# Will this change to a Trainium2 kernel pass its check?

The kernel runs 3 model parts in a row (sana, mpt1b, qwenmoe) on the 8 cores of one Trainium2 chip. It is written with Tile and Bass and kept as a source tree under src/, which a build step joins into one file. The check builds it, runs it in the instruction-level simulator with the race detector on, and compares the outputs with a reference. The source before the change passes.

## The change

~~~diff
--- a/src/common/matmul.py
+++ b/src/common/matmul.py
@@ -2,5 +2,6 @@
     end = len(lhs) - 1
     for t, l in enumerate(lhs):
         for out, w in outs:
-            kn.nc.tensor.matmul(out, lhsT=l, rhs=w[t], start=first and t == 0, stop=last and t == end)
+            one = kn.nc.tensor.matmul(out, lhsT=l, rhs=w[t], start=first and t == 0, stop=last and t == end)
+    return one
 
--- /dev/null
+++ b/src/common/order.py
@@ -0,0 +1,5 @@
+from concourse import mybir
+WAIT = mybir.DependencyInfo(mybir.DependencyClass.Sync, mybir.DependencyReason.DATA)
+def hold(kn, engine, event, reason):
+    kn.tc.add_manual_dep(engine.nop().ins, event.ins.name, WAIT, reason=reason)
+
--- a/src/common/stream.py
+++ b/src/common/stream.py
@@ -1,12 +1,13 @@
 from src.common.base import BF16, P
+from src.common.order import hold
 RING = 12
-DESCRIPTOR = 2048
+DESCRIPTOR = 1024
 def cut(src):
     run = 2 * src.shape[-1]
     return {"max_dma_last_dim": DESCRIPTOR} if run > DESCRIPTOR and run % DESCRIPTOR == 0 else {}
 class Stream:
     def __init__(self, kn):
-        self.tc, self.nc, self.turn = kn.tc, kn.nc, 0
+        self.kn, self.tc, self.nc, self.turn = kn, kn.tc, kn.nc, 0
         self.ring = [kn.tc.alloc_semaphore(f"stream{i}") for i in range(RING)]
     def load(self, pieces, queue=None):
         queue = queue or self.nc.sync
@@ -20,6 +21,8 @@
                 for sem, (_, loads) in zip(sems, group):
                     for dst, src in loads:
                         queue.dma_start(out=dst, in_=src, **cut(src)).then_inc(sem, 16)
+    def hold(self, event):
+        hold(self.kn, self.nc.sync, event, "loads keep clear of the exchange")
 class Weights:
     def __init__(self, kn, name, cuts, columns):
         self.cuts, self.tiles = list(zip(cuts, cuts[1:])), []
--- a/src/mpt1b/mlp.py
+++ b/src/mpt1b/mlp.py
@@ -8,7 +8,7 @@
     w, h, r = kn["mpt_up"], kn.tile("m_hid", [P, UP], BF16), kn["m_rstd", ("m_x2", s)][:]
     lhs = [kn["g1"][:, s, k, :] for k in range(KT)]
     for i, a in enumerate(halves):
-        accumulate(kn, lhs, [(a[:], [w[k][:, i * HALF : (i + 1) * HALF] for k in range(KT)])])
+        kn.kept["event", "m_up", s] = accumulate(kn, lhs, [(a[:], [w[k][:, i * HALF : (i + 1) * HALF] for k in range(KT)])])
         kn.nc.scalar.activation(out=h[:, i * HALF : (i + 1) * HALF], in_=a[:], func=ACTF.Gelu_apprx_tanh, scale=r)
     return h
 def turn_hidden(kn, s, h):
--- a/src/mpt1b/oproj.py
+++ b/src/mpt1b/oproj.py
@@ -7,7 +7,7 @@
 def project(kn, s):
     acc = kn.psum("acc", [P, COLS], F32)
     w = kn["mpt1b_o"]
-    accumulate(kn, [kn["g0"][:, s, k, :] for k in range(KT)], [(acc[:], [w[k] for k in range(KT)])])
+    kn.kept["event", "m_o", s] = accumulate(kn, [kn["g0"][:, s, k, :] for k in range(KT)], [(acc[:], [w[k] for k in range(KT)])])
     x2 = kn["m_x2"][:, s, :]
     kn.nc.vector.tensor_tensor(out=x2, in0=kn["x3"][:, s, 0:COLS], in1=acc[:], op=ALU.add)
     norm.send_stats(kn, ("m_x2", s), x2)
--- a/src/mpt1b/plan.py
+++ b/src/mpt1b/plan.py
@@ -3,8 +3,8 @@
     "mpt1b_q": ("r3", 0, 1), "mpt1b_k": ("r3", ROWS, 1), "mpt1b_v": ("r3", 2 * ROWS, 1), "mpt1b_o": ("r4", 0, 1),
     "mpt_up": ("r1", 0, 1), "mpt_down": ("r2", 0, 1),
     "m_qk": ("b", 0, 2), "m_v": ("b", 2048, 1), "m_kt": ("b", 3584, 1), "m_qt": ("b", 5120, 3), "m_p": ("b", 6656, 4), "m_pt": ("b", 9728, 2),
-    "m_hid": ("b", 0, 2), "m_hid_t": ("b", 4096, 2), "m_part": ("a", 0, 2),
-    "m_x2": ("c", 0, 1), "y1": ("c", 4480, 3), "m_rows": ("c", 6720, 2), "m_cols": ("c", 7744, 5),
+    "m_hid": ("b", 0, 2), "m_hid_t": ("b", 4096, 2), "m_part": ("r4", 0, 2),
+    "m_x2": ("c", 0, 1), "y1": ("b", 9728, 3), "m_rows": ("c", 6720, 2), "m_cols": ("c", 7744, 5),
     "slope": ("con", 1952, 1), "slope_row": ("con", 1984, 1), "place": ("con", 2496, 1),
     "m_max": ("con", 3264, 4), "m_sum": ("con", 3392, 4), "m_rstd": ("con", 3520, 6), "gains": ("d", 1152, 1),
 }
--- a/src/mpt1b/qkv.py
+++ b/src/mpt1b/qkv.py
@@ -9,7 +9,7 @@
     accs = [kn.psum("acc", [P, COLS], F32) for _ in range(3)]
     r = kn["m_rstd", ("x3", s)][:]
     weights = [[kn[f"mpt1b_{n}"][k] for k in range(KT)] for n in "qkv"]
-    accumulate(kn, [kn["g1"][:, s, k, :] for k in range(KT)], [(a[:], w) for a, w in zip(accs, weights)])
+    kn.kept["event", "m_qkv", s] = accumulate(kn, [kn["g1"][:, s, k, :] for k in range(KT)], [(a[:], w) for a, w in zip(accs, weights)])
     qk = kn.tile("m_qk", [P, 2 * COLS], BF16)
     kn.nc.vector.tensor_scalar(out=qk[:, 0:COLS], in0=accs[0][:], scalar1=r, scalar2=SCALE, op0=ALU.mult, op1=ALU.mult)
     kn.evac.scale(qk[:, COLS:], accs[1][:], r, "act")
--- a/src/qwenmoe/plan.py
+++ b/src/qwenmoe/plan.py
@@ -1,6 +1,6 @@
 ROWS = 16 * 256 * 2
 PLACES = {
-    "qwenmoe_q": ("r3", 0, 1), "qwenmoe_k": ("r3", ROWS, 1), "qwenmoe_v": ("r3", 2 * ROWS, 1), "q_wo": ("r4", 0, 1),
+    "qwenmoe_q": ("r3", 0, 1), "qwenmoe_k": ("r3", ROWS, 1), "qwenmoe_v": ("r3", 2 * ROWS, 1), "q_wo": ("r1", 0, 1),
     "key_t": ("kt", 0, 1), "k_raw": ("a", 0, 4), "values": ("x", 0, 1), "q_ht": ("st", 2112, 1),
     "q_bias": ("b", 8192, 1), "q_cos": ("d", 0, 1), "q_sin": ("d", 256, 1), "q_p": ("con", 1984, 1), "sum_tmp": ("con", 768, 1), "eye16": ("con", 768, 1),
 }
--- a/src/sana/plan.py
+++ b/src/sana/plan.py
@@ -7,6 +7,6 @@
     "sana_qt": ("b", 5120, 2), "state": ("b", 6656, 1), "key_sum": ("b", 7424, 1), "den": ("b", 7456, 2), "scaled": ("b", 7520, 1),
     "xn": ("c", 0, 2), "res": ("c", 0, 1), "x3": ("c", 4480, 1),
     "rows0": ("c", 6720, 1), "rows1": ("c", 7488, 1), "rows2": ("c", 8256, 1), "rows3": ("c", 9024, 1), "rows4": ("c", 9792, 1),
-    "sana_g_m": ("d", 0, 1), "sana_b_m": ("d", 576, 1), "x_own": ("r3", 0, 1), "b_o": ("r3", 2240, 1),
+    "sana_g_m": ("d", 0, 1), "sana_b_m": ("d", 576, 1), "x_own": ("kt", 0, 1), "b_o": ("kt", 2240, 1),
 }
 
--- a/src/schedule.py
+++ b/src/schedule.py
@@ -28,7 +28,6 @@
     load(loads.up(kn))
     for prepare in (state.prepare, down.prepare, keys.prepare, attend.prepare, kn.const.attention):
         prepare(kn)
-    load(keys.load(kn, i) for i in range(4))
     load(loads.down(kn))
     load(norms.gain_loads(kn) + attend.slope_loads(kn))
     load(mpt_loads.qkv(kn))
@@ -48,28 +47,18 @@
     mix.send_mix(kn, 2, mixes[2])
     mixes[3] = mix.mix(kn, 3, qkv.turn_queries(kn, qs[3]))
     mix.send_mix(kn, 3, mixes[3])
-    keys.turn(kn, 0, "act")
-    keys.turn(kn, 1, "dve")
-    keys.turn(kn, 2, "act")
-    keys.turn(kn, 3, "dve")
-    kn.stream.load(keys.load(kn, i) for i in range(4, 8))
-    kn.stream.load(mpt_loads.output(kn))
-    kn.stream.load(mpt_loads.up(kn))
     oproj.project_out(kn, 0)
     oproj.project_out(kn, 1)
     oproj.project_out(kn, 2)
     up.send_normal(kn, 0, up.second_norm(kn, 0))
     oproj.project_out(kn, 3)
     up.send_normal(kn, 1, up.second_norm(kn, 1))
-    keys.turn(kn, 4, "act")
     up.send_normal(kn, 2, up.second_norm(kn, 2))
-    keys.turn(kn, 5, "dve")
     up.send_normal(kn, 3, up.second_norm(kn, 3))
     hs = {0: up.up(kn, 0)}
     for s in range(1, 4):
         hs[s] = up.up(kn, s)
         up.send_hidden(kn, s - 1, hs[s - 1])
-    keys.turn(kn, 6, "act")
     up.send_hidden(kn, 3, hs[3])
     down.down(kn, 0)
     down.down(kn, 1)
@@ -77,17 +66,16 @@
     norms.send_normal(kn, "h1", 0, norms.first(kn, 0))
     down.down(kn, 3)
     norms.send_normal(kn, "h1", 1, norms.first(kn, 1))
-    keys.turn(kn, 7, "act")
     norms.send_normal(kn, "h1", 2, norms.first(kn, 2))
-    for s in range(4):
-        down.send_rows(kn, s)
-        down.store(kn, s)
 def mpt1b(kn):
     mpt_qkv.prepare(kn)
     mpt_oproj.prepare(kn)
     qk, ps = {}, {}
     qk[0] = mpt_qkv.project(kn, 0)
     attend.slope_rows(kn)
+    kn.stream.hold(kn["event", "m_qkv", 0])
+    kn.stream.load(mpt_loads.output(kn))
+    kn.stream.load(mpt_loads.up(kn))
     for s in range(3):
         if s < 2:
             qk[s + 1] = mpt_qkv.project(kn, s + 1)
@@ -96,18 +84,26 @@
         if s:
             attend.send_mix(kn, s - 1, ps[s - 1])
     attend.send_mix(kn, 2, ps[2])
+    for s in range(3):
+        mpt_oproj.project(kn, s)
+    for s in range(3):
+        norms.send_normal(kn, "m_h2", s, norms.second(kn, s))
+    hs = {0: mpt_mlp.up(kn, 0)}
+    kn.stream.hold(kn["event", "m_up", 0])
     kn.stream.load(mpt_loads.down(kn))
-    kn.stream.load(q_loads.values(kn))
+    kn.stream.load(keys.load(kn, i) for i in range(4))
+    hs[1] = mpt_mlp.up(kn, 1)
+    for s in range(4):
+        down.send_rows(kn, s)
+        down.store(kn, s)
+    mpt_mlp.turn_hidden(kn, 0, hs[0])
+    mpt_mlp.down(kn, 0)
+    for i, engine in enumerate(("act", "dve", "act", "dve")):
+        keys.turn(kn, i, engine)
+    kn.stream.load(keys.load(kn, i) for i in range(4, 8))
     kn.stream.load(q_loads.small(kn))
     kn.stream.load(q_loads.qkv(kn))
-    for s in range(3):
-        mpt_oproj.project(kn, s)
-    kn.stream.load(q_loads.output(kn))
-    for s in range(3):
-        norms.send_normal(kn, "m_h2", s, norms.second(kn, s))
-    hs = {0: mpt_mlp.up(kn, 0), 1: mpt_mlp.up(kn, 1)}
-    mpt_mlp.turn_hidden(kn, 0, hs[0])
-    mpt_mlp.down(kn, 0)
+    kn.stream.load(q_loads.values(kn))
     mpt_mlp.turn_hidden(kn, 1, hs[1])
     mpt_mlp.down(kn, 1)
     out.reduce(kn, 0)
@@ -116,10 +112,13 @@
     return hs[2]
 def last(kn, hidden):
     q_qkv.project(kn)
+    kn.stream.load(q_loads.output(kn))
     mpt_mlp.turn_hidden(kn, 2, hidden)
     q_qkv.rotate(kn)
     q_attend.new_score(kn)
     mpt_mlp.down(kn, 2)
+    for i, engine in enumerate(("act", "dve", "act", "dve")):
+        keys.turn(kn, 4 + i, engine)
     q_qkv.masked(kn)
     out.reduce(kn, 1)
     for s in range(2):
~~~

## Review

The diff moves loads, key turns and the store calls around src/schedule.py, and it moves q_wo, x_own, b_o, m_part and y1 to other regions. Starting from the schedule hunks: in what order do the unchanged and changed calls stand in src/schedule.py before the change?

~~~text
$ cat -n src/schedule.py | sed -n '1,80p'
1	from src.common import vectors
2	from src.mpt1b import attend, norms, out
3	from src.mpt1b import loads as mpt_loads
4	from src.mpt1b import mlp as mpt_mlp
5	from src.mpt1b import oproj as mpt_oproj
6	from src.mpt1b import qkv as mpt_qkv
7	from src.qwenmoe import attend as q_attend
8	from src.qwenmoe import keys
9	from src.qwenmoe import loads as q_loads
10	from src.qwenmoe import norm as q_norm
11	from src.qwenmoe import oproj as q_oproj
12	from src.qwenmoe import qkv as q_qkv
13	from src.sana import down, ln1, loads, mix, oproj, qkv, state, up
14	def head(kn):
15	    load = kn.stream.load
16	    load([ln1.load(kn, 0), ln1.vector_loads(kn), ln1.load(kn, 1), ln1.load(kn, 2), ln1.load(kn, 3)], kn.nc.scalar)
17	    load(loads.heads(kn, "kv", (0, 4, 8, 12, 17)))
18	    load(loads.heads(kn, "q", (0, 8, 17)))
19	    xs = [ln1.normal(kn, s) for s in range(2)]
20	    vectors.turn(kn, "ln1_vec", kn["vec_rows"])
21	    for prepare in (ln1.bias_rows, qkv.prepare):
22	        prepare(kn)
23	    later = []
24	    qkv.keys_values(kn, (0, 1), xs, ("act",), [lambda: later.append(ln1.normal(kn, 2)), lambda: later.append(ln1.normal(kn, 3))])
25	    load(oproj.residual_loads(kn))
26	    load(loads.output(kn))
27	    load(up.vector_loads(kn))
28	    load(loads.up(kn))
29	    for prepare in (state.prepare, down.prepare, keys.prepare, attend.prepare, kn.const.attention):
30	        prepare(kn)
31	    load(keys.load(kn, i) for i in range(4))
32	    load(loads.down(kn))
33	    load(norms.gain_loads(kn) + attend.slope_loads(kn))
34	    load(mpt_loads.qkv(kn))
35	    qkv.keys_values(kn, (2, 3), later, ("act", "dve"))
36	def sana(kn):
37	    qs, mixes = {}, {}
38	    qkv.prepare_rows(kn)
39	    oproj.residual(kn)
40	    qs[0] = qkv.queries(kn, 0)
41	    state.collect(kn)
42	    kn.const.sequences(kn)
43	    for s in range(1, 4):
44	        qs[s] = qkv.queries(kn, s)
45	        if s > 1:
46	            mix.send_mix(kn, s - 2, mixes[s - 2])
47	        mixes[s - 1] = mix.mix(kn, s - 1, qkv.turn_queries(kn, qs[s - 1]))
48	    mix.send_mix(kn, 2, mixes[2])
49	    mixes[3] = mix.mix(kn, 3, qkv.turn_queries(kn, qs[3]))
50	    mix.send_mix(kn, 3, mixes[3])
51	    keys.turn(kn, 0, "act")
52	    keys.turn(kn, 1, "dve")
53	    keys.turn(kn, 2, "act")
54	    keys.turn(kn, 3, "dve")
55	    kn.stream.load(keys.load(kn, i) for i in range(4, 8))
56	    kn.stream.load(mpt_loads.output(kn))
57	    kn.stream.load(mpt_loads.up(kn))
58	    oproj.project_out(kn, 0)
59	    oproj.project_out(kn, 1)
60	    oproj.project_out(kn, 2)
61	    up.send_normal(kn, 0, up.second_norm(kn, 0))
62	    oproj.project_out(kn, 3)
63	    up.send_normal(kn, 1, up.second_norm(kn, 1))
64	    keys.turn(kn, 4, "act")
65	    up.send_normal(kn, 2, up.second_norm(kn, 2))
66	    keys.turn(kn, 5, "dve")
67	    up.send_normal(kn, 3, up.second_norm(kn, 3))
68	    hs = {0: up.up(kn, 0)}
69	    for s in range(1, 4):
70	        hs[s] = up.up(kn, s)
71	        up.send_hidden(kn, s - 1, hs[s - 1])
72	    keys.turn(kn, 6, "act")
73	    up.send_hidden(kn, 3, hs[3])
74	    down.down(kn, 0)
75	    down.down(kn, 1)
76	    down.down(kn, 2)
77	    norms.send_normal(kn, "h1", 0, norms.first(kn, 0))
78	    down.down(kn, 3)
79	    norms.send_normal(kn, "h1", 1, norms.first(kn, 1))
80	    keys.turn(kn, 7, "act")
~~~

Those lines give the old order: keys.load at line 31 stood before oproj.residual at line 39, and keys.turn at lines 51-54 and 64-80. With x_own and b_o moved onto "kt", from the plan hunks: which region, offset and buffer count does every placed tile have in src/?

~~~text
$ grep -rnE '\("(a|b|c|d|r1|r2|r3|r4|kt|x|st|con)", |PLACES|"kt"|REGIONS|region' src
src/mpt1b/plan.py:2:PLACES = {
src/mpt1b/plan.py:3:    "mpt1b_q": ("r3", 0, 1), "mpt1b_k": ("r3", ROWS, 1), "mpt1b_v": ("r3", 2 * ROWS, 1), "mpt1b_o": ("r4", 0, 1),
src/mpt1b/plan.py:4:    "mpt_up": ("r1", 0, 1), "mpt_down": ("r2", 0, 1),
src/mpt1b/plan.py:5:    "m_qk": ("b", 0, 2), "m_v": ("b", 2048, 1), "m_kt": ("b", 3584, 1), "m_qt": ("b", 5120, 3), "m_p": ("b", 6656, 4), "m_pt": ("b", 9728, 2),
src/mpt1b/plan.py:6:    "m_hid": ("b", 0, 2), "m_hid_t": ("b", 4096, 2), "m_part": ("a", 0, 2),
src/mpt1b/plan.py:7:    "m_x2": ("c", 0, 1), "y1": ("c", 4480, 3), "m_rows": ("c", 6720, 2), "m_cols": ("c", 7744, 5),
src/mpt1b/plan.py:8:    "slope": ("con", 1952, 1), "slope_row": ("con", 1984, 1), "place": ("con", 2496, 1),
src/mpt1b/plan.py:9:    "m_max": ("con", 3264, 4), "m_sum": ("con", 3392, 4), "m_rstd": ("con", 3520, 6), "gains": ("d", 1152, 1),
src/main.py:19:        kn = Kernel(tc, ins, outs, Arena(tc, stack, memory.REGIONS, memory.PLACES, memory.BANKS))
src/main.py:24:            kn.kept["x", s] = kn.arena.tile("x", [P, 2240], BF16, part=s, at=4480 * s)
src/main.py:27:        kn.ex = Exchange(kn, stack, SETS, [kn[t][:] for t in ("g0", "g1", "stats", "q_ht", ("x", 0), ("x", 1), ("x", 2), ("x", 3))])
src/qwenmoe/plan.py:2:PLACES = {
src/qwenmoe/plan.py:3:    "qwenmoe_q": ("r3", 0, 1), "qwenmoe_k": ("r3", ROWS, 1), "qwenmoe_v": ("r3", 2 * ROWS, 1), "q_wo": ("r4", 0, 1),
src/qwenmoe/plan.py:4:    "key_t": ("kt", 0, 1), "k_raw": ("a", 0, 4), "values": ("x", 0, 1), "q_ht": ("st", 2112, 1),
src/qwenmoe/plan.py:5:    "q_bias": ("b", 8192, 1), "q_cos": ("d", 0, 1), "q_sin": ("d", 256, 1), "q_p": ("con", 1984, 1), "sum_tmp": ("con", 768, 1), "eye16": ("con", 768, 1),
src/sana/plan.py:3:PLACES = {
src/sana/plan.py:4:    "sana_wk": ("r1", 0, 1), "sana_wv": ("r1", QKV, 1), "sana_wq": ("r1", 2 * QKV, 1),
src/sana/plan.py:5:    "sana_wo": ("r2", 0, 1), "sana_wup": ("r2", W, 1), "sana_wdown": ("r2", 2 * W, 1),
src/sana/plan.py:6:    "sana_k": ("b", 0, 1), "sana_v": ("b", 2304, 1), "cols": ("b", 0, 5),
src/sana/plan.py:7:    "sana_qt": ("b", 5120, 2), "state": ("b", 6656, 1), "key_sum": ("b", 7424, 1), "den": ("b", 7456, 2), "scaled": ("b", 7520, 1),
src/sana/plan.py:8:    "xn": ("c", 0, 2), "res": ("c", 0, 1), "x3": ("c", 4480, 1),
src/sana/plan.py:9:    "rows0": ("c", 6720, 1), "rows1": ("c", 7488, 1), "rows2": ("c", 8256, 1), "rows3": ("c", 9024, 1), "rows4": ("c", 9792, 1),
src/sana/plan.py:10:    "sana_g_m": ("d", 0, 1), "sana_b_m": ("d", 576, 1), "x_own": ("r3", 0, 1), "b_o": ("r3", 2240, 1),
src/common/arena.py:5:    def __init__(self, tc, stack, regions, places, banks):
src/common/arena.py:7:        for name, size in regions.items():
src/common/arena.py:13:        region, offset, bufs = self.places[name]
src/common/arena.py:14:        start, size = self.start[region]
src/common/arena.py:16:        assert offset + at + bufs * slot <= size, f"{name}: {offset + at} + {bufs} x {slot} bytes in {region} of {size}"
src/memory.py:1:from src.mpt1b.plan import PLACES as MPT1B
src/memory.py:2:from src.qwenmoe.plan import PLACES as QWENMOE
src/memory.py:3:from src.sana.plan import PLACES as SANA
src/memory.py:4:REGIONS = {
src/memory.py:8:    "kt": 16384,
src/memory.py:21:    "g0": ("g0", 0, 1), "g1": ("g1", 0, 1), "x": ("x", 0, 1), "stats": ("st", 0, 1),
src/memory.py:22:    "ident": ("con", 0, 1), "block": ("con", 256, 1), "causal": ("con", 512, 1),
src/memory.py:23:    "vec_rows": ("con", 768, 1), "ln1_vec": ("con", 1024, 1), "ln_stats": ("con", 1184, 2),
src/memory.py:24:    "sum16": ("con", 1440, 1), "odd16": ("con", 1472, 1), "ones": ("con", 1504, 1), "half": ("con", 1536, 1),
src/memory.py:25:    "stat_out": ("con", 1568, 6), "mean_var": ("con", 1760, 4), "rstd": ("con", 1888, 2),
src/memory.py:27:PLACES = COMMON | SANA | MPT1B | QWENMOE
~~~

The grep shows shared bytes: "y1" would lie on "m_pt" at "b" 9728, "m_part" on "mpt1b_o" in "r4", "q_wo" on "mpt_up" in "r1", and "x_own" and "b_o" on "key_t" in "kt"; it pointed to src/common/arena.py. How does that arena create tiles, and what bounds or ordering does it give for tiles that overlap?

~~~text
$ cat -n src/common/arena.py | sed -n '1,60p'
1	import concourse.bass as bass
2	from src.common.base import width
3	BANK = 2048
4	class Arena:
5	    def __init__(self, tc, stack, regions, places, banks):
6	        self.start, at = {}, 0
7	        for name, size in regions.items():
8	            self.start[name], at = (at, size), at + size
9	        self.places, self.banks = places, banks
10	        self.sbuf = stack.enter_context(tc.sbuf_pool(name="arena", bufs=1))
11	        self.bank = stack.enter_context(tc.tile_pool(name="banks", bufs=1, space=bass.MemoryType.PSUM))
12	    def tile(self, name, shape, dtype, part=None, at=0):
13	        region, offset, bufs = self.places[name]
14	        start, size = self.start[region]
15	        slot = -(-width(shape, dtype) // 32) * 32
16	        assert offset + at + bufs * slot <= size, f"{name}: {offset + at} + {bufs} x {slot} bytes in {region} of {size}"
17	        tag = name if part is None else f"{name}_{part}"
18	        return self.sbuf.tile(shape, dtype, name=tag, tag=tag, bufs=bufs, offset=start + offset + at)
19	    def psum(self, tag, shape, dtype):
20	        first, bufs = self.banks[tag]
21	        assert width(shape, dtype) <= BANK, f"{tag}: {shape} is more than a bank"
22	        return self.bank.tile(shape, dtype, name=tag, tag=tag, bufs=bufs, offset=first * BANK)
~~~

Lines 12-18 of src/common/arena.py place each tile with an explicit offset in one pool and give no ordering themselves, so lifetimes decide. Starting from the moved names in the plan hunks: which lines in src/ create, write or read y1, m_part, q_wo, x_own, b_o, key_t, k_raw, m_pt and values?

~~~text
$ grep -rnE '"(y1|m_part|q_wo|x_own|b_o|key_t|k_raw|m_pt|values|mpt1b_o|mpt_up|m_x2|m_hid_t)"' src
src/mpt1b/mlp.py:8:    w, h, r = kn["mpt_up"], kn.tile("m_hid", [P, UP], BF16), kn["m_rstd", ("m_x2", s)][:]
src/mpt1b/mlp.py:16:    ht = kn.keep("m_hid_t", [P, UP // P, P], BF16, slot=s)
src/mpt1b/mlp.py:20:    w, ht = kn["mpt_down"], kn["m_hid_t", s]
src/mpt1b/mlp.py:23:    part = kn.tile("m_part", [P, D], BF16)
src/mpt1b/plan.py:3:    "mpt1b_q": ("r3", 0, 1), "mpt1b_k": ("r3", ROWS, 1), "mpt1b_v": ("r3", 2 * ROWS, 1), "mpt1b_o": ("r4", 0, 1),
src/mpt1b/plan.py:4:    "mpt_up": ("r1", 0, 1), "mpt_down": ("r2", 0, 1),
src/mpt1b/plan.py:5:    "m_qk": ("b", 0, 2), "m_v": ("b", 2048, 1), "m_kt": ("b", 3584, 1), "m_qt": ("b", 5120, 3), "m_p": ("b", 6656, 4), "m_pt": ("b", 9728, 2),
src/mpt1b/plan.py:6:    "m_hid": ("b", 0, 2), "m_hid_t": ("b", 4096, 2), "m_part": ("a", 0, 2),
src/mpt1b/plan.py:7:    "m_x2": ("c", 0, 1), "y1": ("c", 4480, 3), "m_rows": ("c", 6720, 2), "m_cols": ("c", 7744, 5),
src/mpt1b/loads.py:12:    return Weights(kn, "mpt1b_o", (0, 8, KT), COLS).pieces(lambda a, b, t: [(t[:], src[:, a:b, :])])
src/mpt1b/loads.py:15:    return Weights(kn, "mpt_up", range(0, KT + 1, step), UP).pieces(lambda a, b, t: [(t[:], w[:, a:b, :])])
src/mpt1b/attend.py:29:    pt = kn.tile("m_pt", [P, s + 1, P], BF16)
src/mpt1b/out.py:9:    y = kn.keep("y1", [P, COLS], BF16, slot=s)
src/mpt1b/out.py:10:    kn.nc.vector.tensor_tensor(out=y[:], in0=kn["m_x2"][:, s, :], in1=acc[:], op=ALU.add)
src/mpt1b/out.py:14:    kn.ex.send(("y1", s), rows(kn, s), kn["y1", s][:], "R p c -> S p (R c)")
src/mpt1b/out.py:15:    kn.ex.arrived(("y1", s), [rows(kn, s)])
src/mpt1b/norms.py:20:    return center(kn, "m_x2", s, kn["m_x2"][:, s, :], 1)
src/mpt1b/oproj.py:6:    kn.keep("m_x2", [P, SLOTS, COLS], F32)
src/mpt1b/oproj.py:9:    w = kn["mpt1b_o"]
src/mpt1b/oproj.py:11:    x2 = kn["m_x2"][:, s, :]
src/mpt1b/oproj.py:13:    norm.send_stats(kn, ("m_x2", s), x2)
src/qwenmoe/norm.py:7:    y = kn["y1", 0]
src/qwenmoe/plan.py:3:    "qwenmoe_q": ("r3", 0, 1), "qwenmoe_k": ("r3", ROWS, 1), "qwenmoe_v": ("r3", 2 * ROWS, 1), "q_wo": ("r4", 0, 1),
src/qwenmoe/plan.py:4:    "key_t": ("kt", 0, 1), "k_raw": ("a", 0, 4), "values": ("x", 0, 1), "q_ht": ("st", 2112, 1),
src/qwenmoe/loads.py:11:    return Weights(kn, "q_wo", (0, 1, 2), D).pieces(lambda a, b, t: [(t[:], src[:, a:b, :])])
src/qwenmoe/loads.py:13:    t = kn.keep("values", [P, PAIRS, 2, E], BF16)
src/qwenmoe/attend.py:40:    acc, cache = kn.psum("aux", [P, HEADS, SEQS], F32), kn["values"]
src/qwenmoe/oproj.py:8:    part, w, mix = scratch.view(kn, "part"), kn["q_wo"], scratch.view(kn, "mix")
src/qwenmoe/keys.py:7:    kn.keep("key_t", [P, P, QUARTER], BF16)
src/qwenmoe/keys.py:9:    raw = kn.keep("k_raw", [P, STEP, E], BF16, slot=i)
src/qwenmoe/keys.py:13:    raw, ps = kn["k_raw", i], kn.psum("tp", [P, STEP, P], BF16)
src/qwenmoe/keys.py:16:    kn.evac.copy(kn["key_t"][:, :, i * STEP : (i + 1) * STEP], ps[:].rearrange("e j p -> e p j"), engine)
src/qwenmoe/keys.py:18:    return kn["key_t"][:, 4 * pair : 4 * pair + 4, :].rearrange("e q j -> e (q j)")
src/sana/plan.py:10:    "sana_g_m": ("d", 0, 1), "sana_b_m": ("d", 576, 1), "x_own": ("r3", 0, 1), "b_o": ("r3", 2240, 1),
src/sana/oproj.py:7:    x, b = kn.keep("x_own", [P, 4, COLS], BF16), kn.keep("b_o", [P, COLS], BF16)
src/sana/oproj.py:15:    kn.nc.gpsimd.tensor_tensor(out=res[:], in0=kn["x_own"][:], in1=kn["b_o"][:].unsqueeze(1).to_broadcast([P, 4, COLS]), op=ALU.add)
~~~

The grep shows y1 written at src/mpt1b/out.py:9-10 and read at src/qwenmoe/norm.py:7, m_part created at src/mpt1b/mlp.py:23, and x_own read at src/sana/oproj.py:15. From "q_bias" at "b" 8192 in the plan lines: what shape and readers has q_bias, and what are the constants?

~~~text
$ grep -rnE 'q_bias"\]|"q_bias"|^(D|COLS|UP|KT|HALF|STEP|QUARTER|SLOTS|P|E|W|PAIRS|HEADS|SEQS|BANKS)\b.*=|^    "[a-z0-9]+": [0-9]+,|scratch\.(keep|view|place|prepare)|def (keep|tile|psum|view|__getitem__)|BANKS|"(acc|tp|aux|big)": \(' src
src/mpt1b/config.py:1:D = 2048
src/mpt1b/config.py:2:KT = 16
src/mpt1b/config.py:3:HEADS, E = 2, 128
src/mpt1b/config.py:4:COLS = HEADS * E
src/mpt1b/config.py:5:UP = 1024
src/mpt1b/config.py:6:SLOTS = 3
src/mpt1b/mlp.py:5:HALF = 512
src/main.py:17:def tile_stack_sana_mpt1b_qwenmoe_kernel(tc, ins, outs):
src/main.py:19:        kn = Kernel(tc, ins, outs, Arena(tc, stack, memory.REGIONS, memory.PLACES, memory.BANKS))
src/qwenmoe/config.py:1:D = 2048
src/qwenmoe/config.py:2:KT = 16
src/qwenmoe/config.py:3:SEQS = 16
src/qwenmoe/config.py:4:HEADS, E = 2, 128
src/qwenmoe/config.py:5:COLS = HEADS * E
src/qwenmoe/config.py:7:PAIRS = SEQS * HEADS
src/qwenmoe/scratch.py:10:def view(kn, name):
src/qwenmoe/plan.py:5:    "q_bias": ("b", 8192, 1), "q_cos": ("d", 0, 1), "q_sin": ("d", 256, 1), "q_p": ("con", 1984, 1), "sum_tmp": ("con", 768, 1), "eye16": ("con", 768, 1),
src/qwenmoe/loads.py:18:    bias, cos, sin = kn.keep("q_bias", [16, 3, COLS], BF16), kn.keep("q_cos", [16, 2, E // 2], BF16), kn.keep("q_sin", [16, 2, E // 2], BF16)
src/qwenmoe/attend.py:5:    dve, small = kn.nc.vector, scratch.view(kn, "small")
src/qwenmoe/attend.py:6:    product = scratch.view(kn, "cross")[:, 0:HEADS, :]
src/qwenmoe/attend.py:7:    dve.tensor_tensor(out=product, in0=scratch.view(kn, "turned")[:, HEADS:, :], in1=scratch.view(kn, "q"), op=ALU.mult)
src/qwenmoe/attend.py:10:    sc, qm = kn.psum("aux", [SEQS, HEADS, PAST], F32), scratch.view(kn, "masked")
src/qwenmoe/attend.py:16:    dve, act, small = kn.nc.vector, kn.nc.scalar, scratch.view(kn, "small")
src/qwenmoe/attend.py:29:    diag = scratch.view(kn, "diag")
src/qwenmoe/attend.py:38:    pt = scratch.view(kn, "pt")
src/qwenmoe/attend.py:42:        pe.matmul(acc[:, h, :], lhsT=scratch.view(kn, "v")[:, h * E : (h + 1) * E], rhs=scratch.view(kn, "diag")[:, h, :], start=True, stop=False)
src/qwenmoe/attend.py:47:    kn.evac.copy(scratch.view(kn, "mix"), acc[:], "dve")
src/qwenmoe/qkv.py:9:    r, qk = norm.scale(kn), scratch.view(kn, "qk").rearrange("p a b -> p (a b)")
src/qwenmoe/qkv.py:10:    for i, out in enumerate((qk[:, 0:COLS], qk[:, COLS:], scratch.view(kn, "v"))):
src/qwenmoe/qkv.py:11:        kn.nc.vector.scalar_tensor_tensor(out=out, in0=accs[i][:], scalar=r, in1=kn["q_bias"][:, i, :], op0=ALU.mult, op1=ALU.add)
src/qwenmoe/qkv.py:15:    qk, out, cross = (scratch.view(kn, n) for n in ("qk", "turned", "cross"))
src/qwenmoe/qkv.py:22:    dve.tensor_scalar(out=scratch.view(kn, "q"), in0=out[:, 0:HEADS, :], scalar1=SCALE, scalar2=None, op0=ALU.mult)
src/qwenmoe/qkv.py:26:        kn.nc.tensor.transpose(out=ps[:, h, :], in_=scratch.view(kn, "q")[:, h, :], identity=kn.const.ident[0:SEQS, 0:SEQS])
src/qwenmoe/qkv.py:29:        kn.nc.vector.tensor_tensor(out=scratch.view(kn, "masked")[:, h], in0=q, in1=kn.const.eye16[:], op=ALU.mult)
src/qwenmoe/oproj.py:8:    part, w, mix = scratch.view(kn, "part"), kn["q_wo"], scratch.view(kn, "mix")
src/qwenmoe/oproj.py:19:    got, x, y = received(kn), rows(kn, 0), scratch.view(kn, "rows")
src/qwenmoe/keys.py:4:STEP, CHUNKS = 8, 8
src/qwenmoe/keys.py:5:QUARTER = STEP * CHUNKS
src/sana/config.py:2:D = 2240
src/sana/config.py:3:SLOTS = (128, 256, 384, 0)
(65 lines in all)
~~~

The lines give q_bias [16, 3, 256] in BF16, 1536 bytes from "b" 8192 to 9728, so it ends where y1 would begin; they did not show the region sizes or where scratch lies. The grep pointed to src/qwenmoe/scratch.py:10: which tile and bytes do the scratch views use while keys 4-7 are turned in last?

~~~text
$ cat -n src/qwenmoe/scratch.py | sed -n '1,30p'
1	from src.common.base import BF16, F32
2	SIZE = {F32: 4, BF16: 2}
3	VIEWS = {
4	    "q": ("g1", 0, (16, 2, 128), BF16), "v": ("g1", 512, (16, 256), BF16), "masked": ("g1", 1024, (128, 2, 16, 16), BF16),
5	    "pt": ("g1", 2048, (128, 4, 16), BF16), "mix": ("g1", 2176, (128, 2, 16), BF16), "diag": ("g1", 2240, (16, 2, 16), BF16),
6	    "small": ("g1", 2304, (16, 6, 2), F32), "cross": ("g1", 2560, (16, 4, 128), F32),
7	    "qk": ("g0", 0, (16, 4, 128), F32), "turned": ("g0", 2048, (16, 4, 128), F32),
8	    "part": ("g0", 0, (16, 2048), BF16), "rows": ("g1", 0, (16, 2048), BF16),
9	}
10	def view(kn, name):
11	    buf, at, shape, dtype = VIEWS[name]
12	    flat = kn[buf][0 : shape[0], 3, :, :].rearrange("p k t -> p (k t)")
13	    if dtype == F32:
14	        flat = flat.bitcast(F32)
15	    n = 1
16	    for d in shape[1:]:
17	        n *= d
18	    at //= SIZE[dtype]
19	    flat = flat[:, at : at + n]
20	    if len(shape) == 3:
21	        return flat.rearrange("p (a b) -> p a b", a=shape[1])
22	    return flat.rearrange("p (a b c) -> p a b c", a=shape[1], b=shape[2]) if len(shape) == 4 else flat
~~~

The src/mpt1b/plan.py hunk and src/mpt1b/mlp.py:23 name m_part, which would lie on mpt1b_o in "r4"; the earlier grep did not show who reads it. In src/mpt1b/mlp.py, how is m_part written and sent, what do up and turn_hidden do, and which buffers and PSUM tiles are taken?

~~~text
$ cat -n src/mpt1b/mlp.py | sed -n '1,40p'
1	from src.common import transpose
2	from src.common.base import ACTF, BF16, F32, P
3	from src.common.matmul import accumulate
4	from src.mpt1b.config import COLS, D, KT, UP
5	HALF = 512
6	def up(kn, s):
7	    halves = [kn.psum("acc", [P, HALF], F32) for _ in range(2)]
8	    w, h, r = kn["mpt_up"], kn.tile("m_hid", [P, UP], BF16), kn["m_rstd", ("m_x2", s)][:]
9	    lhs = [kn["g1"][:, s, k, :] for k in range(KT)]
10	    for i, a in enumerate(halves):
11	        accumulate(kn, lhs, [(a[:], [w[k][:, i * HALF : (i + 1) * HALF] for k in range(KT)])])
12	        kn.nc.scalar.activation(out=h[:, i * HALF : (i + 1) * HALF], in_=a[:], func=ACTF.Gelu_apprx_tanh, scale=r)
13	    return h
14	def turn_hidden(kn, s, h):
15	    ps = transpose.blocks(kn, h, UP // P)
16	    ht = kn.keep("m_hid_t", [P, UP // P, P], BF16, slot=s)
17	    for i, e in enumerate(("dve", "act")):
18	        kn.evac.copy(ht[:, 4 * i : 4 * i + 4, :], ps[:, 4 * i : 4 * i + 4, :], e)
19	def down(kn, s):
20	    w, ht = kn["mpt_down"], kn["m_hid_t", s]
21	    if s == 2:
22	        kn.ex.settle(2)
23	    part = kn.tile("m_part", [P, D], BF16)
24	    for c in range(0, D, HALF):
25	        acc = kn.psum("acc", [P, HALF], F32)
26	        accumulate(kn, [ht[:, k, :] for k in range(UP // P)], [(acc[:], [w[k][:, c : c + HALF] for k in range(UP // P)])])
27	        kn.evac.copy(part[:, c : c + HALF], acc[:], ("dve", "act")[c // HALF % 2])
28	    got = received(kn, s)
29	    kn.ex.send(("part", s), got, part[:].rearrange("p (r c) -> p r c", c=COLS), "R p S c -> S p R c", spread="rearrange")
30	    kn.ex.arrived(("part", s), [got])
31	def received(kn, s):
32	    return kn["g0"][:, s, 0:16, :].rearrange("p (r c) t -> p r (c t)", c=2)
~~~

Scratch views lie in slot 3 of g0 and g1, outside "a"; src/mpt1b/mlp.py:21-29 shows the third m_part, of a tag with two slots, guarded by kn.ex.settle(2) before it is made at line 23. From kn.ex.settle and down.send_rows: what does the exchange count, which semaphore sets does it rotate, and does moving four sends shift settle(2)?

~~~text
$ cat -n src/common/exchange.py | sed -n '1,80p'
1	from collections import deque
2	from src.common.base import GROUPS
3	DEPTH = 4
4	class Exchange:
5	    def __init__(self, kn, stack, sets, shared):
6	        self.cc = stack.enter_context(kn.tc.collective(replica_groups=GROUPS, sems=sets + DEPTH, shared_outs=shared))
7	        self.free, self.ring = list(self.cc.sems[DEPTH:]), deque(self.cc.sems[:DEPTH])
8	        self.sets, self.leaving = {}, deque()
9	        self.sent = kn.nc.gpsimd.remote_dma_broadcast_local_sem_inc
10	    def send(self, key, dst, src, pattern, sizes=None, spread="repeat"):
11	        one = self.sets.get(key)
12	        if one is None:
13	            self.settle(DEPTH - 1)
14	            one = self.sets[key] = {"landed": self.free.pop(0), "left": self.ring[0], "due": 0, "sources": []}
15	            self.ring.rotate(-1)
16	            self.leaving.append(one)
17	        one["due"] += self.cc.remote_dma_broadcast_einops(
18	            dst, src, remote_sem=one["landed"], local_sem=one["left"], sizes=sizes, **{spread: pattern}
19	        )
20	        one["sources"].append(src)
21	    def arrived(self, key, buffers):
22	        self.cc.wait_inc(self.sets[key]["landed"], self.sets[key]["due"], acquire=buffers)
23	    def settle(self, leave=0):
24	        while len(self.leaving) > leave:
25	            one = self.leaving.popleft()
26	            n = self.sent * len(one["sources"])
27	            self.cc.wait_inc(one["left"], n, acquire_for_writing=one["sources"], block_collective=True)
~~~

settle(2) at src/common/exchange.py:23-27 retires all but the two latest keys, so the moved row sends would precede part 0 and leave the tail that guards m_part alike. From the moved down.send_rows and down.store in the schedule hunk: which tile do they read and land in, and on which queue does the store stand?

~~~text
$ cat -n src/sana/down.py | sed -n '1,45p'
1	from src.common import norm
2	from src.common.base import ALU, BF16, P
3	from src.sana.config import COLS, HID_KT, HID_P, SLOTS
4	from src.sana.project import project
5	def prepare(kn):
6	    kn.keep("x3", [P, 4, COLS], BF16)
7	    kn.nc.gpsimd.memset(kn["g0"][96:P, :, HID_KT - 1, :], 1.0)
8	def down(kn, s):
9	    acc = project(kn, kn["g0"], kn["sana_wdown"], s, [HID_P] * (HID_KT - 1) + [HID_P + 1])
10	    x3 = kn["x3"][:, s, :]
11	    kn.nc.vector.tensor_tensor(out=x3, in0=kn["res"][:, s, :], in1=acc[:], op=ALU.add)
12	    if s < 3:
13	        norm.send_stats(kn, ("x3", s), x3[:, 0:256])
14	def send_rows(kn, s):
15	    x, x3 = kn["x", s], kn["x3"][:, s, :]
16	    kn.ex.send(("y0", s), x[:, 0:2048], x3[:, 0:256], "R p c -> S p (R c)")
17	    kn.ex.send(("y0", s), x[:, 2048:], x3[:, 256:COLS], "R p c -> S p (R c)")
18	    kn.ex.arrived(("y0", s), [x[:]])
19	def store(kn, s):
20	    kn.nc.sync.dma_start(out=kn.outs[0][SLOTS[s] : SLOTS[s] + P, :], in_=kn["x", s][:])
~~~

The row sends read x3 at "c" 4480 and land in x; the store at line 20 stands on the sync queue, and x3 ends at 6720, clear of the moved y1. From the stream.py hunk: how does the ring of 12 semaphores count loads?

~~~text
$ cat -n src/common/stream.py | sed -n '1,45p'
1	from src.common.base import BF16, P
2	RING = 12
3	DESCRIPTOR = 2048
4	def cut(src):
5	    run = 2 * src.shape[-1]
6	    return {"max_dma_last_dim": DESCRIPTOR} if run > DESCRIPTOR and run % DESCRIPTOR == 0 else {}
7	class Stream:
8	    def __init__(self, kn):
9	        self.tc, self.nc, self.turn = kn.tc, kn.nc, 0
10	        self.ring = [kn.tc.alloc_semaphore(f"stream{i}") for i in range(RING)]
11	    def load(self, pieces, queue=None):
12	        queue = queue or self.nc.sync
13	        pieces = list(pieces)
14	        for at in range(0, len(pieces), RING):
15	            group = pieces[at : at + RING]
16	            sems = [self.ring[(self.turn + i) % RING] for i in range(len(group))]
17	            self.turn += len(group)
18	            done = {(sem, 16 * len(loads)): [tile] for sem, (tile, loads) in zip(sems, group)}
19	            with self.tc.tile_critical(done=done):
20	                for sem, (_, loads) in zip(sems, group):
21	                    for dst, src in loads:
22	                        queue.dma_start(out=dst, in_=src, **cut(src)).then_inc(sem, 16)
23	class Weights:
24	    def __init__(self, kn, name, cuts, columns):
25	        self.cuts, self.tiles = list(zip(cuts, cuts[1:])), []
26	        for i, (a, b) in enumerate(self.cuts):
27	            self.tiles.append(kn.arena.tile(name, [P, b - a, columns], BF16, part=i, at=a * columns * 2))
28	        kn.kept[name] = self
29	    def __getitem__(self, k):
30	        return next(t[:, k - a, :] for (a, b), t in zip(self.cuts, self.tiles) if a <= k < b)
31	    def pieces(self, loads):
32	        return [(t, list(loads(a, b, t))) for (a, b), t in zip(self.cuts, self.tiles)]
33	def piece(tile, *loads):
34	    return tile, list(loads)
~~~

src/common/stream.py:16-22 adds 16 for each dma_start and awaits 16 times the loads of a piece; these lines did not show whether a smaller descriptor or a reused semaphore alters the count. From order.py's add_manual_dep and cut's max_dma_last_dim: do those arguments exist in the libraries?

~~~text
$ grep -rnE 'max_dma_last_dim|def add_manual_dep|def nop\b|class Dependency(Info|Class|Reason)|^ +DATA\b|^ +Sync\b|overlapping tile|overlap.*(release|live)' lib/concourse
(library or docs, not printed)
~~~

The grep pointed to tile_rust.pyi:675 and mybir.pyi:734-776, confirming that Sync, DATA, nop and max_dma_last_dim exist; it did not show full signatures or splitting. Ring reuse stays unsettled: keys 4-7 would be loaded before the Qwen weights and turned after q_qkv.project. From q_loads in the schedule hunk: how many pieces has small, against the ring of 12?

~~~text
$ cat -n src/qwenmoe/loads.py | sed -n '1,40p'
1	from src.common.base import BF16, P
2	from src.common.rows import spread
3	from src.common.split import k_major
4	from src.common.stream import Weights
5	from src.mpt1b import loads as mpt_loads
6	from src.qwenmoe.config import COLS, D, E, HEADS, PAIRS
7	def qkv(kn):
8	    return mpt_loads.qkv(kn, "qwenmoe")
9	def output(kn):
10	    src = k_major(kn.ins["qwenmoe_w_o"][:, :])
11	    return Weights(kn, "q_wo", (0, 1, 2), D).pieces(lambda a, b, t: [(t[:], src[:, a:b, :])])
12	def values(kn, step=4):
13	    t = kn.keep("values", [P, PAIRS, 2, E], BF16)
14	    view = t[:].rearrange("p (b h) j e -> p b h j e", h=HEADS)
15	    src = kn.ins["qwenmoe_v_past"][:, :, :, :].rearrange("b h (p j) e -> p b h j e", j=2)
16	    return [(t, [(view[:, b : b + step], src[:, b : b + step]) for b in range(0, PAIRS // HEADS, step)])]
17	def small(kn):
18	    bias, cos, sin = kn.keep("q_bias", [16, 3, COLS], BF16), kn.keep("q_cos", [16, 2, E // 2], BF16), kn.keep("q_sin", [16, 2, E // 2], BF16)
19	    out = [(bias, [spread(bias[:, i, :], kn.ins[f"qwenmoe_b_{n}"][:], 16) for i, n in enumerate("qkv")])]
20	    for t, n in ((cos, "cos"), (sin, "sin")):
21	        out.append((t, [spread(t[:, i, :], kn.ins[f"qwenmoe_{n}"][0, :], 16) for i in range(2)]))
22	    return out
~~~

small makes three pieces (lines 17-22); qkv is delegated to the MPT loads, so its count was not shown and ring reuse stays open. Offsets, send order and queue order disclosed no firing hazard. Does the check agree that the changed kernel passes?

## Verdict

1. The change delays key loads, key turns and y0 sends, moves five tiles and adds sync holds.
2. "b": q_bias is 16-row, 3 x 256 x 2 = 1536 bytes, 8192 to 9728 (qwenmoe/loads.py:18). y1 begins at 9728, 3 x 512 = 1536 bytes, ending like m_pt, 2 x 768. y1 leaves x3's bytes, so late y0 sends still read x3 (down.py:15-17).
3. "r4": m_part needs 2 x 4096 = 8192 bytes, as did q_wo, 2 x 2048 x 2. mpt1b_o is read in oproj.project, before down. Moving q_wo to "r1" keeps its load off bytes a remote send may read; mpt_up's reads stand earlier.
4. Third m_part: settle(2) (mlp.py:21-23, exchange.py:23-27) guards it; y0 keys now precede part 0, leaving the tail alike.
5. "kt": key_t is kept before residual reads x_own. Formerly mpt1b_q was likewise kept and loaded in "r3" before that read; Tile's rule was not read, so this is likely safe, not closed.
6. Sync order: holds wait for matmuls whose weights stand ahead; keys 4-7 follow turns 0-3. No cycle was seen.
7. The weightiest risk is ring reuse: keys 4-7 plus three small pieces plus uncounted qkv pieces may exceed 12 before q_qkv.project. tile_critical was not read; it stays open, likely harmless.
8. The 1024 limit and add_manual_dep's signature remain open, likely accepted. Outcome: passes.

Forecast: passes.

## The check

~~~text
tile_stack_sana_mpt1b_qwenmoe.py: 48 modules, 1192 lines
Relative error of output 0 in the simulator: 2.700e-03
Relative error of output 1 in the simulator: 4.006e-03
Relative error of output 2 in the simulator: 4.901e-03
1 passed
~~~

## What the pass rests on

The check answered that the changed kernel passes, without showing why. The plan hunk for q_wo in "r1" is the candidate choice, because m_part now occupies "r4". In the changed src/schedule.py, where do q_loads.output, mpt_mlp.down(kn, 2) and the later calls up to the Qwen output projection stand?

~~~text
$ cat -n src/schedule.py | sed -n '70,145p'
70	def mpt1b(kn):
71	    mpt_qkv.prepare(kn)
72	    mpt_oproj.prepare(kn)
73	    qk, ps = {}, {}
74	    qk[0] = mpt_qkv.project(kn, 0)
75	    attend.slope_rows(kn)
76	    kn.stream.hold(kn["event", "m_qkv", 0])
77	    kn.stream.load(mpt_loads.output(kn))
78	    kn.stream.load(mpt_loads.up(kn))
79	    for s in range(3):
80	        if s < 2:
81	            qk[s + 1] = mpt_qkv.project(kn, s + 1)
82	        mpt_qkv.turn_qk(kn, s, qk[s])
83	        ps[s] = [attend.scores(kn, s, h) for h in range(2)]
84	        if s:
85	            attend.send_mix(kn, s - 1, ps[s - 1])
86	    attend.send_mix(kn, 2, ps[2])
87	    for s in range(3):
88	        mpt_oproj.project(kn, s)
89	    for s in range(3):
90	        norms.send_normal(kn, "m_h2", s, norms.second(kn, s))
91	    hs = {0: mpt_mlp.up(kn, 0)}
92	    kn.stream.hold(kn["event", "m_up", 0])
93	    kn.stream.load(mpt_loads.down(kn))
94	    kn.stream.load(keys.load(kn, i) for i in range(4))
95	    hs[1] = mpt_mlp.up(kn, 1)
96	    for s in range(4):
97	        down.send_rows(kn, s)
98	        down.store(kn, s)
99	    mpt_mlp.turn_hidden(kn, 0, hs[0])
100	    mpt_mlp.down(kn, 0)
101	    for i, engine in enumerate(("act", "dve", "act", "dve")):
102	        keys.turn(kn, i, engine)
103	    kn.stream.load(keys.load(kn, i) for i in range(4, 8))
104	    kn.stream.load(q_loads.small(kn))
105	    kn.stream.load(q_loads.qkv(kn))
106	    kn.stream.load(q_loads.values(kn))
107	    mpt_mlp.turn_hidden(kn, 1, hs[1])
108	    mpt_mlp.down(kn, 1)
109	    out.reduce(kn, 0)
110	    q_norm.send_normal(kn)
111	    hs[2] = mpt_mlp.up(kn, 2)
112	    return hs[2]
113	def last(kn, hidden):
114	    q_qkv.project(kn)
115	    kn.stream.load(q_loads.output(kn))
116	    mpt_mlp.turn_hidden(kn, 2, hidden)
117	    q_qkv.rotate(kn)
118	    q_attend.new_score(kn)
119	    mpt_mlp.down(kn, 2)
120	    for i, engine in enumerate(("act", "dve", "act", "dve")):
121	        keys.turn(kn, 4 + i, engine)
122	    q_qkv.masked(kn)
123	    out.reduce(kn, 1)
124	    for s in range(2):
125	        out.send_rows(kn, s)
126	    scores = q_attend.scores(kn)
127	    q_attend.softmax(kn, scores)
128	    out.reduce(kn, 2)
129	    out.send_rows(kn, 2)
130	    q_attend.values(kn)
131	    q_oproj.project(kn)
132	    for s in range(3):
133	        out.store(kn, s)
134	    q_oproj.finish(kn)
135	def run(kn):
136	    with kn.tc.manual_schedule():
137	        head(kn)
138	        sana(kn)
139	        last(kn, mpt1b(kn))
140	        kn.ex.settle()
~~~

The lines show q_loads.output at 115, the third down at 119, and q_oproj.project at 131, so q_wo and the third m_part are both alive between. From src/qwenmoe/oproj.py:8 in the earlier grep: is q_wo read there by matmuls whose mix depends on work behind the third m_part's evacuations?

~~~text
$ cat -n src/qwenmoe/oproj.py | sed -n '1,30p'
1	from src.common.base import BF16, F32, P
2	from src.common.matmul import accumulate
3	from src.mpt1b.out import rows
4	from src.qwenmoe import scratch
5	from src.qwenmoe.config import D, HEADS, SEQS
6	CHUNK = 512
7	def project(kn):
8	    part, w, mix = scratch.view(kn, "part"), kn["q_wo"], scratch.view(kn, "mix")
9	    for c in range(0, D, CHUNK):
10	        acc = kn.psum("acc", [SEQS, CHUNK], F32)
11	        accumulate(kn, [mix[:, h, :] for h in range(HEADS)], [(acc[:], [w[h][:, c : c + CHUNK] for h in range(HEADS)])])
12	        kn.evac.copy(part[:, c : c + CHUNK], acc[:], ("dve", "act")[c // CHUNK % 2])
13	    got = received(kn)
14	    kn.ex.send(("y2", 0), got, part, "R p c -> S (R p) c")
15	    kn.ex.arrived(("y2", 0), [got])
16	def received(kn):
17	    return kn["g0"][:, 0, 0:16, :].rearrange("p k t -> p (k t)")
18	def finish(kn):
19	    got, x, y = received(kn), rows(kn, 0), scratch.view(kn, "rows")
20	    for c in range(0, D, CHUNK):
21	        acc, at = kn.psum("acc", [SEQS, CHUNK], F32), slice(c, c + CHUNK)
22	        accumulate(kn, [kn.const.odd16[:], kn.const.sum16[:]], [(acc[:], [x[:, at], got[:, at]])])
23	        kn.evac.copy(y[:, at], acc[:], ("dve", "act")[c // CHUNK % 2])
24	    kn.nc.sync.dma_start(out=kn.outs[2][:, :], in_=y)
~~~

The lines answer yes: q_wo is read by matmuls at src/qwenmoe/oproj.py:11 beside mix, and src/qwenmoe/attend.py:47 copies mix on "dve", as half of the m_part evacuations at src/mpt1b/mlp.py:27 run on "dve". With q_wo alone back at "r4" 0, under the moved m_part, does the kernel still get past the third m_part?

The choice of "r1" for q_wo keeps its 8192 bytes off the two m_part slots now in "r4". In "r4", q_wo is made at src/schedule.py:115 before the third m_part at line 119, yet it is last read at line 131. The third m_part then needs bytes that q_wo holds. Its "dve" evacuations stand before the "dve" copy of mix, which the q_wo matmuls need. So m_part waits for q_wo's release and q_wo's last read waits for work behind m_part: Tile's scheduler should report a deadlock at the build.

~~~diff
--- a/src/qwenmoe/plan.py
+++ b/src/qwenmoe/plan.py
@@ -1,6 +1,6 @@
 ROWS = 16 * 256 * 2
 PLACES = {
-    "qwenmoe_q": ("r3", 0, 1), "qwenmoe_k": ("r3", ROWS, 1), "qwenmoe_v": ("r3", 2 * ROWS, 1), "q_wo": ("r1", 0, 1),
+    "qwenmoe_q": ("r3", 0, 1), "qwenmoe_k": ("r3", ROWS, 1), "qwenmoe_v": ("r3", 2 * ROWS, 1), "q_wo": ("r4", 0, 1),
     "key_t": ("kt", 0, 1), "k_raw": ("a", 0, 4), "values": ("x", 0, 1), "q_ht": ("st", 2112, 1),
     "q_bias": ("b", 8192, 1), "q_cos": ("d", 0, 1), "q_sin": ("d", 256, 1), "q_p": ("con", 1984, 1), "sum_tmp": ("con", 768, 1), "eye16": ("con", 768, 1),
 }
~~~

Tile's scheduler likely reports the third m_part waiting for a slot held by q_wo, with core 0 stuck, and no simulated core should run.

~~~text
tile_stack_sana_mpt1b_qwenmoe.py: 48 modules, 1192 lines
E   concourse.bass_interp.DeadlockException: Deadlock detected!
E   Tile m_part_2300 (needed by I-2310, InstTensorCopy from src/common/evac.py:14) is waiting for a slot of tag 'm_part' (without tag= or offset=, a tile's tag is its name) of pool 'arena' (bufs=2); live tiles on the bytes of that tag's free slots: q_wo_0_2270, q_wo_1_2271.
E   Tile tp_2363 (needed by I-2364, InstMatmult from src/qwenmoe/keys.py:15) is waiting for a slot of tag 'tp' (without tag= or offset=, a tile's tag is its name) of pool 'banks' (bufs=2); all of that tag's slots are held by tp_2343, tp_2353.
E   If the tiles on a line above must be live at the same time, raise bufs= for their tag or give some of them another tag.
E   If tiles on the same bytes must be live at the same time, give one of them other bytes, for example with offset= or a larger ring window.
Core 0 deadlocked waiting for tile slot m_part_2300 (space=SB, bytes=524288, tag=Some("m_part_arena_95")) in I-2310
Core 0 deadlocked waiting for tile slot m_part_2300 (space=SB, bytes=524288, tag=Some("m_part_arena_95")) in I-2320
Core 0 deadlocked waiting for tile slot tp_2363 (space=PSUM, bytes=262144, tag=Some("tp_banks_98")) in I-2364
(cores stuck: [0]; every core's waits and its program are in check.log)
1 failed
~~~

## Why

The change moves m_part to "r4" and q_wo to "r1", and the check passed. In the changed src/schedule.py, q_wo is loaded at line 115, the third m_part is made in mpt_mlp.down at line 119, and q_wo is read in q_oproj.project at line 131. Two of that m_part's four evacuations (src/mpt1b/mlp.py:27) stand on "dve" before the "dve" copy of mix that q_wo's matmuls read. With q_wo alone back in "r4", Tile's scheduler reported a deadlock at the build: m_part_2300 waited for a slot, with q_wo_0_2270 and q_wo_1_2271 live on the slots' bytes. The runs do not isolate the other moves, the reordered loads or the holds.

In these runs, the kernel passed with q_wo and m_part in different regions and deadlocked with both in "r4", q_wo loaded before the third m_part and read after it.

Read before the verdict: src/schedule.py:1-80, src/common/arena.py:1-60, src/qwenmoe/scratch.py:1-30, src/mpt1b/mlp.py:1-40, src/common/exchange.py:1-80, src/sana/down.py:1-45, src/common/stream.py:1-45, src/qwenmoe/loads.py:1-40.
